# Will this change to a Trainium2 kernel pass its check?

The kernel runs 3 model parts in a row (pe, gru, lumina) on the 8 cores of one Trainium2 chip. It is written with Tile and Bass and kept as a source tree under src/, which a build step joins into one file. The check builds it, runs it in the instruction-level simulator with the race detector on, and compares the outputs with a reference. The source before the change passes.

## The change

~~~diff
--- a/src/common/banks.py
+++ b/src/common/banks.py
@@ -38,9 +38,9 @@
     ("mean", (3, 4), "l_qkv", "l_qkv", ()),
     ("l_v", (6, 7), "l_qkv", "l_qkv", ()),
     ("l_score", (0, 1, 2), "l_att", "l_att", ()),
-    ("l_max", (3, 4, 5), "l_att", "l_att", ()),
+    ("l_max", (3, 4, 6), "l_att", "l_att", ()),
     ("l_out", (3, 4, 5), "l_att", "l_att", ("l_max",)),
-    ("l_row", (6, 7), "l_att", "l_att", ()),
+    ("l_row", (7, 6), "l_att", "l_att", ("l_max",)),
     ("warm_att", (7,), "l_att", "l_att", ("l_row",)),
     ("early", (7,), "l_att", "l_att", ("l_row", "warm_att")),
     ("part", (0, 1, 2, 6), "l_wo", "l_wo", ()),
--- a/src/lumina/attention.py
+++ b/src/lumina/attention.py
@@ -2,7 +2,7 @@
 from src.common.names import ACT, AXIS, P
 from src.lumina.config import HEADS, SCALE, TILES, TOKENS
 BANKS_MAX, BANKS_ROW, BANKS_SCORE, BANKS_OUT = (banks.of(n) for n in ("l_max", "l_row", "l_score", "l_out"))
-def run(k, turns, v, beside, idle):
+def run(k, turns, v, beside, idle, spare):
     nc, sb = k.nc, k.sb
     maxima, rows, probs, done = {}, {}, {}, {}
     turns[2].hold(k.pe)
@@ -17,6 +17,7 @@
     for h in range(HEADS):
         copier = (k.act, k.act, k.dve)[h]
         rows[h] = copier, softmax.max_rows(k, sb.l_m2[:, 2 * h : 2 * h + 2], maxima[h], TILES, ring, sb.l_qa[64:65, h], copier)
+    spare()
     for h in range(HEADS):
         ps = sb.bank(BANKS_SCORE[h])
         k.pe.after(*rows[h])
--- a/src/lumina/layer.py
+++ b/src/lumina/layer.py
@@ -19,8 +19,8 @@
         self.turn = enter.spread_angles(k, self.batch)
     def make(self):
         self.mark = self.turn()
-def weigh_heads(k, turns, v, early):
-    mixed = attention.run(k, turns, v, early.seed, early.make)
+def weigh_heads(k, turns, v, early, spare):
+    mixed = attention.run(k, turns, v, early.seed, early.make, spare)
     early.keep()
     output.partials(k, mixed)
 def middle(k, x, idle, fill):
--- a/src/lumina/plan.py
+++ b/src/lumina/plan.py
@@ -70,7 +70,7 @@
 AFTER_TRUNK = ("l_recv", "l_h2all", "l_rsall", "l_u", "l_bgu", "l_PT", "l_lnr", "l_rl", "l_m2", "l_send", "l_x2", "l_x2b", "l_c", "l_sq2", "l_rstd", "l_h2", "l_hid", "l_sg", "l_y", "l_yn", "g_yT")
 def trunk_use(rows):
     return [row[0] for row in rows if row[0] not in AFTER_TRUNK]
-HEADS_USE = ("k_mats", "k_minus", "pe_y0", "g_hT", "g_w_o", "g_b_o", "g_yT", "l_qa", "l_ka", "l_va", "l_m2", "l_PT", "l_lnr", "l_rl", "l_mix", "l_w_o", "l_send", "l_recv")
+HEADS_USE = ("k_mats", "k_minus", "v_cols", "pe_x2", "pe_y0", "g_hT", "g_w_o", "g_b_o", "g_yT", "l_qa", "l_ka", "l_va", "l_m2", "l_PT", "l_lnr", "l_rl", "l_mix", "l_w_o", "l_send", "l_recv")
 MIDDLE_USE = ("k_mats", "k_eps", "v_cols", "w_dn_last", "pe_hid", "pe_x2", "pe_y0", "pe_y0n", "g_yT", "g_y1", "l_mod", "l_g2", "l_recv", "l_x2", "l_xT", "l_x2b", "l_c", "l_sq2", "l_rstd", "l_h2", "l_h2all", "l_rsall", "l_w_gate", "l_w_up", "l_sh2", "l_bgu")
 TAIL_USE = (
     "k_mats", "l_mod", "l_recv", "l_x2", "l_h2all", "l_rsall", "l_u", "l_bgu", "l_w_gate", "l_w_up", "l_w_down", "l_sg", "l_hid", "l_send", "l_y", "l_yn",
--- a/src/schedule.py
+++ b/src/schedule.py
@@ -41,10 +41,9 @@
         wide_rows, narrow_rows = (0, sb.pe_y0n[:, 0, 0:768], (k.act, wide)), (8, sb.pe_y0n[0:32, 1, 0:768], (k.act, narrow))
         k.x.to_first([y0.pieces(k, wide_rows, narrow_rows), y1.pieces(k, (4, sb.g_y1[0:32, 1], (k.act, last)))])
         turns, v = project.run(k, folded, angles.mark, ones, seventh.some)
-        mlp.output_chunk(k, y, 7, seventh.ps, seventh.mark)
     early = gru.Early(k, g)
     with passage(k, "heads", plan.HEADS_USE):
-        lumina.weigh_heads(k, turns, v, early)
+        lumina.weigh_heads(k, turns, v, early, lambda: mlp.output_chunk(k, y, 7, seventh.ps, seventh.mark))
     shifted = []
     def send_early():
         free = (k.act, k.act.n), (k.dve, k.dve.n)
~~~

## Review

The diff moves mlp.output_chunk for chunk 7 into attention.run through a new argument spare and changes the banks of l_max and l_row. What does attention.run place before and after the spare() call, on which engines and banks?

~~~text
$ cat -n src/lumina/attention.py | sed -n '1,60p'
1	from src.common import banks, softmax
2	from src.common.names import ACT, AXIS, P
3	from src.lumina.config import HEADS, SCALE, TILES, TOKENS
4	BANKS_MAX, BANKS_ROW, BANKS_SCORE, BANKS_OUT = (banks.of(n) for n in ("l_max", "l_row", "l_score", "l_out"))
5	def run(k, turns, v, beside, idle):
6	    nc, sb = k.nc, k.sb
7	    maxima, rows, probs, done = {}, {}, {}, {}
8	    turns[2].hold(k.pe)
9	    k.pe.after(k.act, v)
10	    for h in range(HEADS):
11	        ps = sb.bank(BANKS_MAX[h])
12	        for t in range(TILES):
13	            inst = nc.tensor.matmul(ps[:, t * TOKENS : (t + 1) * TOKENS], lhsT=sb.l_qa[:, h, t * P : (t + 1) * P], rhs=sb.l_ka[:, h], start=True, stop=True)
14	        k.dve.after(k.pe, k.pe.mark(inst))
15	        maxima[h] = k.dve.mark(nc.vector.reduce_max(out=sb.l_m2[:, 2 * h : 2 * h + 2], in_=ps.rearrange("p (t n) -> p t n", t=TILES), axis=AXIS.X))
16	    ring = softmax.Pass(BANKS_ROW)
17	    for h in range(HEADS):
18	        copier = (k.act, k.act, k.dve)[h]
19	        rows[h] = copier, softmax.max_rows(k, sb.l_m2[:, 2 * h : 2 * h + 2], maxima[h], TILES, ring, sb.l_qa[64:65, h], copier)
20	    for h in range(HEADS):
21	        ps = sb.bank(BANKS_SCORE[h])
22	        k.pe.after(*rows[h])
23	        for t in range(TILES):
24	            inst = nc.tensor.matmul(ps[:, t * TOKENS : (t + 1) * TOKENS], lhsT=sb.l_ka[:, h, t * P : (t + 1) * P], rhs=sb.l_qa[:, h], start=True, stop=True)
25	        k.act.after(k.pe, k.pe.mark(inst))
26	        probs[h] = k.act.mark(nc.scalar.activation(out=sb.l_PT[:, h].rearrange("p t n -> p (t n)"), in_=ps, func=ACT.Exp, scale=SCALE))
27	    for h in range(HEADS):
28	        k.pe.after(k.dve, maxima[h])
29	        beside(h)
30	        for t in range(TILES):
31	            done[h] = softmax.value_unit(k, sb.bank(BANKS_OUT[h])[:, 0:TOKENS], sb.l_va[:, t, h], sb.l_PT[:, h, t], probs[h], t == 0, t == TILES - 1)
32	    idle()
33	    mixed = {}
34	    for group in ((0, 1), (2,)):
35	        slot = group[0] // 2
36	        for h in group:
37	            mine, sums = softmax.halves(h == 1)
38	            k.act.after(k.pe, done[h])
39	            inst = softmax.log(k, sb.l_lnr[mine, slot], sb.bank(BANKS_OUT[h])[sums, 0:TOKENS])
40	        k.act.chain(inst)
41	        rows = slice(0, 64 * len(group))
42	        k.dve.after(k.act, k.act.mark(softmax.inverse(k, sb.l_rl[rows, slot], sb.l_lnr[rows, slot])))
43	        for h in group:
44	            mine = softmax.halves(h == 1)[0]
45	            k.dve.after(k.pe, done[h])
46	            mixed[h] = k.dve.mark(nc.vector.tensor_mul(sb.l_mix[mine, h // 2], sb.bank(BANKS_OUT[h])[mine, 0:TOKENS], sb.l_rl[mine, slot]))
47	    return mixed
~~~

The lines show l_max of head h on BANKS_MAX[h], then Pass(BANKS_ROW) for three heads; spare() stands after the three row passes. How does softmax.Pass hand out the banks of l_row, and what does max_rows wait for before it writes one and copies it out?

~~~text
$ cat -n src/common/softmax.py | sed -n '1,60p'
1	from src.common.names import ACT, AXIS, P
2	class Pass:
3	    def __init__(self, banks):
4	        self.banks, self.count, self.written, self.read = banks, 0, {}, {}
5	    def take(self, k):
6	        u = self.count
7	        self.count += 1
8	        if u >= len(self.banks):
9	            k.pe.after(*self.read[u - len(self.banks)])
10	        return u, self.banks[u % len(self.banks)]
11	def max_unit(k, ring, q, keys, k0, n, out):
12	    nc = k.nc
13	    u, bank = ring.take(k)
14	    ps = k.sb.bank(bank, -(-n // 512))
15	    for at in range(0, n, 512):
16	        m = min(512, n - at)
17	        inst = nc.tensor.matmul(ps[:, at : at + m], lhsT=q, rhs=keys[:, k0 + at : k0 + at + m], start=True, stop=True)
18	    ring.written[u] = k.pe.mark(inst)
19	    k.dve.after(k.pe, ring.written[u])
20	    ring.read[u] = (k.dve, k.dve.mark(nc.vector.reduce_max(out=out, in_=ps[:, 0:n], axis=AXIS.X)))
21	def max_rows(k, m, mark, count, ring, q_row, copier):
22	    nc = k.nc
23	    u, bank = ring.take(k)
24	    ps = k.sb.bank(bank)[:, 0 : count * P]
25	    k.pe.after(k.dve, mark)
26	    for i in range(count):
27	        lhs = m[:, i : i + 1].broadcast_to([P, P])
28	        inst = nc.tensor.matmul(ps[:, i * P : (i + 1) * P], lhsT=lhs, rhs=k.sb.k_minus[:, :], start=True, stop=True)
29	    ring.written[u] = k.pe.mark(inst)
30	    copier.after(k.pe, ring.written[u])
31	    copy = nc.scalar.copy if copier is k.act else nc.vector.tensor_copy
32	    ring.read[u] = (copier, copier.mark(copy(q_row, ps[64:65])))
33	    return ring.read[u][1]
34	def score_unit(k, ring, q, keys, n, scale, probs, probs_free):
35	    nc = k.nc
36	    u, bank = ring.take(k)
37	    ps = k.sb.bank(bank)[:, 0 : len(keys) * n].rearrange("p (t n) -> p t n", n=n)
38	    for t, tile in enumerate(keys):
39	        inst = nc.tensor.matmul(ps[:, t], lhsT=tile, rhs=q, start=True, stop=True)
40	    ring.written[u] = k.pe.mark(inst)
41	    k.act.after(k.pe, ring.written[u])
42	    k.act.after(*probs_free)
43	    ring.read[u] = (k.act, k.act.mark(nc.scalar.activation(out=probs, in_=ps, func=ACT.Exp, scale=scale)))
44	    return ring.read[u][1]
45	def value_unit(k, out, values, probs, probs_mark, first, last):
46	    k.pe.after(k.act, probs_mark)
47	    return k.pe.mark(k.nc.tensor.matmul(out, lhsT=values, rhs=probs, start=first, stop=last))
48	def weigh_unit(k, out, values, probs, mark, first, last):
49	    k.pe.after(k.act, mark)
50	    for t in range(out.shape[1]):
51	        inst = k.nc.tensor.matmul(out[:, t], lhsT=probs[:, t * P : (t + 1) * P], rhs=values, start=first and t == 0, stop=last, skip_group_check=True)
52	    return inst
53	def halves(odd):
54	    return (slice(64, 128), slice(0, 64)) if odd else (slice(0, 64), slice(64, 128))
55	def log(k, out, sums):
56	    return k.nc.scalar.activation(out=out, in_=sums, func=ACT.Ln)
57	def inverse(k, out, logs):
58	    return k.nc.scalar.activation(out=out, in_=logs, func=ACT.Exp, scale=-1.0)
~~~

The diff itself changes two rows of the bank table, l_max and l_row. Which tiles name banks 5, 6 and 7 in the phases l_qkv and l_att, and what does the last column of a row mean?

~~~text
$ cat -n src/common/banks.py | sed -n '1,80p'
1	from src.common.stages import STAGES
2	ROWS = (
3	    ("tile", (0, 1), "start", "qkv", ()),
4	    ("q", (2,), "start", "qkv", ()),
5	    ("k", (3,), "start", "qkv", ()),
6	    ("pair", (4, 5), "start", "qkv", ()),
7	    ("v", (6,), "start", "qkv", ()),
8	    ("spare", (7,), "start", "qkv", ()),
9	    ("max", (0, 1, 2), "att", "att", ()),
10	    ("max_first", (1, 2, 3, 4), "att", "att", ("max",)),
11	    ("score", (3, 4, 5), "att", "att", ("max_first",)),
12	    ("out", (6, 7), "att", "att", ()),
13	    ("mod", (5,), "att", "att", ("score",)),
14	    ("own", (1, 2), "att", "att", ("max", "max_first")),
15	    ("wo0", (0,), "att", "att", ("max",)),
16	    ("norm0", (1, 2), "att", "att", ("max", "max_first", "own")),
17	    ("wo1", (0,), "wo", "wo", ()),
18	    ("norm1", (1, 2), "wo", "wo", ()),
19	    ("up0", (3, 4, 0, 1), "wo", "up", ("wo1", "norm1")),
20	    ("wo2", (5,), "wo", "wo", ()),
21	    ("norm2", (6, 7), "wo", "wo", ()),
22	    ("up", (2, 5, 6, 7), "up", "up", ()),
23	    ("down", (0, 1, 2, 3), "down", "down", ()),
24	    ("rows0", (4, 7), "gru_out", "gru_out", ()),
25	    ("gate_rx", (0, 1), "gru", "gru", ()),
26	    ("gate_z", (2, 3), "gru", "gru", ()),
27	    ("gate_h", (4,), "gru", "gru", ()),
28	    ("state", (5, 6), "down", "gru", ()),
29	    ("warm_gru", (7,), "gru", "gru", ()),
30	    ("shift", (7, 3), "gru", "gru", ("gate_z", "warm_gru")),
31	    ("angles", (1,), "gru", "gru", ("gate_rx",)),
32	    ("late", (1, 3), "gru", "gru_out", ("gate_rx", "gate_z", "shift", "angles")),
33	    ("norm_x", (0, 2), "gru_out", "l_in", ()),
34	    ("rows1_late", (5,), "gru_out", "l_in", ()),
35	    ("down_last", (5,), "l_in", "l_qkv", ("rows1_late",)),
36	    ("warm_in", (3,), "l_in", "l_in", ()),
37	    ("pack", (0, 1, 2), "l_qkv", "l_qkv", ()),
38	    ("mean", (3, 4), "l_qkv", "l_qkv", ()),
39	    ("l_v", (6, 7), "l_qkv", "l_qkv", ()),
40	    ("l_score", (0, 1, 2), "l_att", "l_att", ()),
41	    ("l_max", (3, 4, 5), "l_att", "l_att", ()),
42	    ("l_out", (3, 4, 5), "l_att", "l_att", ("l_max",)),
43	    ("l_row", (6, 7), "l_att", "l_att", ()),
44	    ("warm_att", (7,), "l_att", "l_att", ("l_row",)),
45	    ("early", (7,), "l_att", "l_att", ("l_row", "warm_att")),
46	    ("part", (0, 1, 2, 6), "l_wo", "l_wo", ()),
47	    ("sum", (7, 0), "l_wo", "l_wo", ("part",)),
48	    ("rows1_early", (2,), "l_wo", "l_wo", ("part",)),
49	    ("l_norm", (3, 4), "l_wo", "l_wo", ()),
50	    ("warm_wo2", (5,), "l_wo", "l_wo", ()),
51	    ("down_late", (5,), "l_wo", "l_wo", ("warm_wo2",)),
52	    ("shift2", (6,), "l_wo", "l_wo", ("part",)),
53	    ("rows0_late", (6,), "l_wo", "l_wo", ("part", "shift2")),
54	    ("gate", (0, 2), "l_ff", "l_ff", ()),
55	    ("gated", (1, 6), "l_ff", "l_ff", ()),
56	    ("part2", (3, 4, 5, 7), "l_down", "l_down", ()),
57	    ("sum2", (0, 6), "l_down", "l_down", ()),
58	    ("rows2", (1, 2, 3, 4), "l_down", "l_down", ("part2",)),
59	)
60	def checked(rows):
61	    stage, table = STAGES.index, {}
62	    for i, (name, banks, first, last, _) in enumerate(rows):
63	        for other, others, a, b, _ in rows[:i]:
64	            meet = stage(first) <= stage(b) and stage(a) <= stage(last) and set(banks) & set(others)
65	            assert not meet or other in rows[i][4], (other, name)
66	        table[name] = banks
67	    return table
68	TABLE = checked(ROWS)
69	def of(name):
70	    banks = TABLE[name]
71	    return banks[0] if len(banks) == 1 else banks
~~~

Pass.take waits at lines 8 and 9 only from the third unit; max_rows waits for its own head's maximum. Row of head 1 would take bank 6 now, which is the l_max bank of head 2; bank 5 belongs to down_last and l_out. Hazards: bank 6 reader against writer, bank 5 reader against l_out, and v_cols, pe_x2 and queue order. Where are bank, after, mark and hold defined?

~~~text
$ grep -rnE 'def (bank|after|mark|hold|chain|passage|output_chunk|some|seed|make|keep|max_rows)\b|output_chunk|seventh|class Early' src
src/pe/mlp.py:51:def output_chunk(k, y, m, ps, mark):
src/pe/mlp.py:72:        output_chunk(k, y, m, ps, k.pe.mark(inst))
src/pe/mlp.py:80:    def some(self, count=HC):
src/pe/attention.py:91:def keep(k, s, j):
src/gru/output.py:8:    def seed(self, parts=(0, 1)):
src/gru/layer.py:26:    def seed():
src/gru/layer.py:36:class Early:
src/gru/layer.py:39:    def seed(self, i):
src/gru/layer.py:41:    def make(self):
src/gru/layer.py:43:    def keep(self):
src/gru/state.py:45:def keep(k, g, s):
src/schedule.py:36:        seventh = mlp.LateChunk(k, 7, banks.of("down_last"), [(k.act, last)])
src/schedule.py:43:        turns, v = project.run(k, folded, angles.mark, ones, seventh.some)
src/schedule.py:44:        mlp.output_chunk(k, y, 7, seventh.ps, seventh.mark)
src/schedule.py:58:        mlp.output_chunk(k, y, 6, sixth.ps, sixth.mark)
src/common/arena.py:31:    def bank(self, first, count=1):
src/common/sections.py:3:def passage(k, name, uses, rows=(), sends=()):
src/common/lines.py:7:    def mark(self, inst):
src/common/lines.py:11:    def chain(self, inst):
src/common/lines.py:15:    def after(self, line, value):
src/common/rope.py:32:    def hold(self, line):
src/common/softmax.py:21:def max_rows(k, m, mark, count, ring, q_row, copier):
src/lumina/layer.py:20:    def make(self):
src/lumina/project.py:12:def seed(k, fold, tiles):
src/lumina/mod.py:29:def keep(k, mark):
src/lumina/fold.py:46:    def seed(self, out, at, n, turned):
~~~

The grep places after and mark in src/common/lines.py at lines 7 to 15 and output_chunk in src/pe/mlp.py at line 51. What does an after with a mark compile to: a wait for exactly that count, or one for the latest instruction of the other engine?

~~~text
$ cat -n src/common/lines.py | sed -n '1,50p'
1	class Line:
2	    def __init__(self, tc, engine, name):
3	        self.e, self.name = engine, name
4	        self.sem = tc.alloc_semaphore(f"line_{name}")
5	        self.n = 0
6	        self.seen = {}
7	    def mark(self, inst):
8	        inst.then_inc(self.sem, 1)
9	        self.n += 1
10	        return self.n
11	    def chain(self, inst):
12	        value = self.mark(inst)
13	        self.after(self, value)
14	        return value
15	    def after(self, line, value):
16	        if value and self.seen.get(line.name, 0) < value:
17	            self.e.wait_ge(line.sem, value)
18	            self.seen[line.name] = value
19	class Batch:
20	    def __init__(self, tc, name):
21	        self.name, self.sem, self.n = name, tc.alloc_semaphore(f"batch_{name}"), 0
22	    def load(self, engine, out, in_):
23	        engine.dma_start(out=out, in_=in_).then_inc(self.sem, 16)
24	        self.n += 16
25	        return self
26	    def done(self, line):
27	        if line.seen.get(self.name, 0) < self.n:
28	            line.e.wait_ge(self.sem, self.n)
29	            line.seen[self.name] = self.n
~~~

The other open side is the moved call. Which engine reads bank 5 in output_chunk, which tiles does it write, and what does LateChunk.some leave in ps and mark?

~~~text
$ cat -n src/pe/mlp.py | sed -n '46,105p'
46	    return act
47	def move_residual(k, mark, cols):
48	    k.pool.after(k.dve, mark)
49	    bias = k.sb.v_bdls[:, :].unsqueeze(2).broadcast_to([P, KC, cols.stop - cols.start])
50	    k.x2_moved = k.pool.mark(k.nc.gpsimd.tensor_add(k.sb.pe_x2[:, :, cols], k.sb.pe_x2e[:, :, cols], bias))
51	def output_chunk(k, y, m, ps, mark):
52	    k.dve.after(k.pe, mark)
53	    y[m] = k.dve.mark(
54	        k.nc.vector.scalar_tensor_tensor(
55	            out=k.sb.pe_y0[:, m], in0=ps, scalar=vectors.col(k, "pe_ls_m", m), in1=k.sb.pe_x2[:, m], op0=ALU.mult, op1=ALU.add
56	        )
57	    )
58	def down(k, act, follow):
59	    nc, sb = k.nc, k.sb
60	    y = {}
61	    k.dve.after(k.pool, k.x2_moved)
62	    for m in range(NOW):
63	        ps = sb.bank(BANKS_DOWN[m % 4])[:, 0:OWN]
64	        k.pe.after(k.act, act[HC // 2])
65	        k.pe.after(k.dve, y.get(m - 4))
66	        for j in range(HC):
67	            if m == 0:
68	                k.pe.after(k.act, act[j])
69	                if j % 4 == 0:
70	                    k.stream.wait(k.pe, f"w_dn{j // 4}")
71	            inst = nc.tensor.matmul(ps, lhsT=sb.w_dn[:, j, m * P : (m + 1) * P], rhs=sb.pe_hid[:, j], start=(j == 0), stop=(j == HC - 1))
72	        output_chunk(k, y, m, ps, k.pe.mark(inst))
73	        follow(m, y[m])
74	    k.down_done = k.pe.n
75	    return y
76	class LateChunk:
77	    def __init__(self, k, m, bank, free=()):
78	        self.k, self.free, self.next = k, free, 0
79	        self.ps, self.cols = k.sb.bank(bank)[:, 0:OWN], slice((m - NOW) * P, (m - NOW + 1) * P)
80	    def some(self, count=HC):
81	        k = self.k
82	        if not self.next:
83	            k.stream.wait(k.pe, "w_dn_last")
84	            for pair in self.free:
85	                k.pe.after(*pair)
86	        for j in range(self.next, min(self.next + count, HC)):
87	            inst = k.nc.tensor.matmul(self.ps, lhsT=k.sb.w_dn_last[:, j, self.cols], rhs=k.sb.pe_hid[:, j], start=(j == 0), stop=(j == HC - 1), skip_group_check=True)
88	        self.next += count
89	        if self.next >= HC:
90	            self.mark = k.pe.mark(inst)
91	class RowsOf:
92	    def __init__(self, k, y, banks):
93	        self.k, self.y = k, y
94	        self.a, self.b = k.sb.bank_bf(banks[0]), k.sb.bank_bf(banks[1])[0:32]
95	    def turn(self, chunks):
96	        k, sb = self.k, self.k.sb
97	        for m in chunks:
98	            k.pe.after(k.dve, self.y[m])
99	            k.nc.tensor.transpose(self.a[:, m * P : (m + 1) * P], sb.pe_y0[:, m, 0:P], sb.k_ident[:, :])
100	            inst = k.nc.tensor.transpose(self.b[:, m * P : (m + 1) * P], sb.pe_y0[:, m, P:OWN], sb.k_ident[:, :])
101	        self.turned = k.pe.mark(inst)
102	    def copy(self, cols):
103	        k, sb = self.k, self.k.sb
104	        k.act.after(k.pe, self.turned)
105	        wide = k.act.mark(k.nc.scalar.copy(sb.pe_y0n[:, 0, cols], self.a[:, cols]))
~~~

The grep places bank at src/common/arena.py line 31. Does bank hand out a raw view at a fixed place, or a pool tile whose slot Tile's scheduler would guard with waits of its own?

~~~text
$ cat -n src/common/arena.py | sed -n '1,60p'
1	from src.common.names import BF, F32, P
2	from src.common.stages import STAGES
3	FIRST, END = 16512, 229344
4	BANK = 512
5	WIDTH = {BF: 2, F32: 4}
6	def row_bytes(shape, dtype):
7	    n = WIDTH[dtype]
8	    for d in shape[1:]:
9	        n *= d
10	    return n
11	def clash(a, b):
12	    (_, at_a, shape_a, type_a, from_a, to_a), (_, at_b, shape_b, type_b, from_b, to_b) = a, b
13	    bytes_meet = at_a < at_b + row_bytes(shape_b, type_b) and at_b < at_a + row_bytes(shape_a, type_a)
14	    stage = STAGES.index
15	    return bytes_meet and stage(from_a) <= stage(to_b) and stage(from_b) <= stage(to_a)
16	class Arena:
17	    def __init__(self, nc, rows):
18	        self.rows = list(rows)
19	        for i, a in enumerate(self.rows):
20	            assert a[1] % 32 == 0 and FIRST + a[1] + row_bytes(a[2], a[3]) <= END, a
21	            for b in self.rows[:i]:
22	                assert not clash(a, b), (a, b)
23	        self._whole = {}
24	        for name, at, shape, dtype, _, _ in self.rows:
25	            self._whole[name] = nc.alloc_sbuf_tensor_at(name, list(shape), dtype, offset=FIRST + at)
26	            setattr(self, name, self._whole[name])
27	        self._psum = nc.alloc_psum_tensor("psum_banks", [P, 8 * BANK], F32)
28	    def whole(self, names):
29	        shapes = {name: shape for name, _, shape, _, _, _ in self.rows}
30	        return [*(self._whole[n][tuple(slice(None) for _ in shapes[n])] for n in names), self._psum[:, :]]
31	    def bank(self, first, count=1):
32	        return self._psum[:, first * BANK : (first + count) * BANK]
33	    def bank_bf(self, first, count=1):
34	        return self.bank(first, count).bitcast(BF)
~~~

The grep places passage at src/common/sections.py line 3, and the diff adds v_cols and pe_x2 to HEADS_USE. Does a passage take its listed tiles with or without dependencies between the instructions inside it?

~~~text
$ cat -n src/common/sections.py | sed -n '1,60p'
1	from contextlib import contextmanager
2	@contextmanager
3	def passage(k, name, uses, rows=(), sends=()):
4	    lines = (k.pe, k.act, k.dve, k.pool) if uses else ()
5	    done = {(r.got, 1): [r.buf[:, :, :]] for r in rows}
6	    if uses:
7	        fin = k.tc.alloc_semaphore(f"fin_{name}")
8	        done[fin, len(lines)] = [*k.sb.whole(uses), *(r.buf[:, :, :] for r in sends)]
9	    with k.tc.tile_critical(name=name, done=done):
10	        yield
11	        for line in lines:
12	            line.after(line, line.n)
13	            line.e.nop().then_inc(fin, 1)
~~~

Line.after waits for the given count or more, and not at all if a wait for that much was already placed; bank is a raw view, and a passage is one tile_critical section, in whose body Tile adds no waits between the instructions. output_chunk reads bank 5 on DVE after row 2's DVE copy, while l_out of head 2 waits for probs and beside(2). Who uses y[7] around the heads passage in the schedule?

~~~text
$ cat -n src/schedule.py | sed -n '22,80p'
22	        angles.spread(k)
23	        ones, folded, y0_rows = enter.blank(k), fold.Fold(k), mlp.RowsOf(k, y, banks.of("rows0"))
24	        weights = lumina.Late(k)
25	        g, late = gru.run(k, entry, weights.beside, folded, angles.make)
26	        x, free = enter.norm_and_send(k, g, late, lambda: y0_rows.turn(range(3)))
27	        weights.behind()
28	        folded.scale()
29	        folded.weights()
30	        last = rows_of(k, sb.l_xT[:, 0:6], (k.dve, x), banks.of("rows1_late"), sb.g_y1[:, 1], k.act)
31	        y0_rows.turn(range(3, 6))
32	        wide, narrow = y0_rows.copy(slice(0, 768))
33	        for line, mark in free:
34	            k.pe.after(line, mark)
35	        project.seed(k, folded, (0,))
36	        seventh = mlp.LateChunk(k, 7, banks.of("down_last"), [(k.act, last)])
37	        k.pe.after(k.act, narrow)
38	        project.seed(k, folded, (1,))
39	        enter.blank_rows(k)
40	        k.x.arrived(k.pool, "nall")
41	        wide_rows, narrow_rows = (0, sb.pe_y0n[:, 0, 0:768], (k.act, wide)), (8, sb.pe_y0n[0:32, 1, 0:768], (k.act, narrow))
42	        k.x.to_first([y0.pieces(k, wide_rows, narrow_rows), y1.pieces(k, (4, sb.g_y1[0:32, 1], (k.act, last)))])
43	        turns, v = project.run(k, folded, angles.mark, ones, seventh.some)
44	        mlp.output_chunk(k, y, 7, seventh.ps, seventh.mark)
45	    early = gru.Early(k, g)
46	    with passage(k, "heads", plan.HEADS_USE):
47	        lumina.weigh_heads(k, turns, v, early)
48	    shifted = []
49	    def send_early():
50	        free = (k.act, k.act.n), (k.dve, k.dve.n)
51	        mark = early.rows()
52	        shifted.append(mlp_of_lumina.shift_columns(k, free))
53	        k.x.arrived(k.pool, "att1")
54	        k.x.to_first([y1.pieces(k, (0, sb.g_y1[0:64, 0], mark))])
55	    with passage(k, "middle", plan.MIDDLE_USE, (y0, y1), (y0_last,)):
56	        sixth = mlp.LateChunk(k, 6, banks.of("down_late"))
57	        x2 = lumina.middle(k, x, send_early, sixth.some)
58	        mlp.output_chunk(k, y, 6, sixth.ps, sixth.mark)
59	        wide, narrow = mlp.late_rows(k, y, banks.of("rows0_late"))
60	        warm(k, banks.of("warm_wo2"), 5)
61	        k.x.arrived(k.pool, "h2b")
62	        y0_last.spread(k, (0, sb.pe_y0n[:, 0, 768:1024], (k.act, wide)), (8, sb.pe_y0n[0:32, 1, 768:1024], (k.act, narrow)))
63	        for out in (y0, y1):
64	            out.arrived(k, k.sp)
65	        k.x.arrived(k.sp, "h2b")
66	        tables.use(k, tables.SILU)
67	    y0.store(k, k.outs[0], slice(0, 768), (k.nc.sync,) * 2)
68	    y1.store(k, k.outs[1])
69	    with passage(k, "wide", (), (y0_last,)):
70	        y0_last.arrived(k, k.sp)
71	    y0_last.store(k, k.outs[0], slice(768, 1024))
72	    with passage(k, "tail", plan.TAIL_USE, y2[:1], y2[1:]):
73	        mlp_of_lumina.run(k, x2, shifted[0], lambda part, rows, *ready: k.x.to_first([y2[part].pieces(k, (0, rows, *ready))]))
74	        k.x.departed(k.pool, k.x.so_far())
75	        y2[0].arrived(k, k.sp)
76	    y2[0].store(k, k.outs[2], slice(0, 768))
77	    with passage(k, "last", (), y2[1:]):
78	        y2[1].arrived(k, k.sp)
79	    y2[1].store(k, k.outs[2], slice(768, 1536), (k.nc.sync, k.nc.scalar))
~~~

The earlier grep puts class Early at src/gru/layer.py line 36. Does its seed, called as beside(h) once per head before its value matmuls, make PE wait for a DVE count late enough to cover the moved read of bank 5?

~~~text
$ cat -n src/gru/layer.py | sed -n '20,60p'
20	    def chunk(self, c, mark):
21	        if c == 0:
22	            state.first(self.k, self.g, self.small, self.blank)
23	        self.last = mark
24	def run(k, entry, start, fold, angles):
25	    g, late = entry.g, output.Output(k, 2, 1, banks.of("late"))
26	    def seed():
27	        k.pe.after(k.act, fold.rows)
28	        warm(k, banks.of("warm_gru"), 2)
29	        late.seed()
30	    def beside(parts):
31	        return lambda: [part() for part in parts]
32	    fills = {3: (fold.scale, fold.scale), 4: (fold.scale, fold.scale), 5: (fold.scale, fold.keep_shift)}
33	    steps.run(k, g, entry.last, {0: start, 4: beside((angles, fold.shift)), 5: seed}, fills)
34	    tables.use(k, tables.ATTENTION)
35	    return g, late
36	class Early:
37	    def __init__(self, k, g):
38	        self.k, self.g, self.part = k, g, output.Output(k, 0, 2, (banks.of("early"),))
39	    def seed(self, i):
40	        self.part.seed((i,))
41	    def make(self):
42	        self.made = self.part.add(self.g, 0)
43	    def keep(self):
44	        k = self.k
45	        k.act.after(k.pe, self.made)
46	        self.kept = k.act.mark(k.nc.scalar.copy(k.sb.g_yT[:, :, :], self.part.banks[0]))
47	    def rows(self):
48	        k = self.k
49	        return k.act, output.rows(k, k.sb.g_yT[:, :, :], (k.act, self.kept), banks.of("rows1_early"), k.sb.g_y1[:, 0], k.act)
~~~

For the build and the bank overlap, what lifetimes do the arena rows of v_cols, pe_x2 and pe_y0 have, and how large are TILES, TOKENS and OWN, which fix the columns that meet in banks 5 and 6?

~~~text
$ grep -rnE '"(v_cols|pe_x2|pe_y0|l_m2|l_qa)", *[0-9A-Z(]|^(TILES|TOKENS|HEADS|OWN|P|STAGES)\b|TILES.*=|^STAGES|\bOWN\b.* = ' src
src/pe/config.py:2:TOKENS, WIDTH, HIDDEN = 1280, 1024, 4096
src/pe/config.py:4:TILES = TOKENS // P
src/pe/config.py:5:OWN = TOKENS // CORES
src/pe/plan.py:4:X_TILES = W_DN + 45056
src/pe/plan.py:37:    ("pe_x2", A0, (P, 8, 160), F32, "up", "l_wo"),
src/pe/plan.py:50:    ("pe_y0", A0 + 19200, (P, 8, 160), BF, "down", "l_wo"),
src/common/stages.py:1:STAGES = ("start", "qkv", "att", "wo", "up", "down", "gru", "gru_out", "l_in", "l_qkv", "l_att", "l_wo", "l_ff", "l_down", "end")
src/common/names.py:7:P = 128
src/common/vectors.py:6:HEADS = (("lumina_gq", "lumina_g_qn", "lumina_g_qn"), ("lumina_gk", "lumina_g_kn", "lumina_g_kn"), ("lumina_gqk", "lumina_g_qn", "lumina_g_kn"))
src/common/vectors.py:17:    ("v_cols", 2048, (P, P), F32, "start", "end"),
src/lumina/config.py:2:TOKENS, WIDTH, HIDDEN = 256, 1536, 4096
src/lumina/config.py:4:HEADS = 3
src/lumina/config.py:5:TILES = TOKENS // P
src/lumina/config.py:6:OWN = 32
src/lumina/plan.py:46:    ("l_qa", W_DN + 19456, (P, 3, 256), BF, "gru", "l_att"),
src/lumina/plan.py:52:    ("l_m2", V0 + 42496, (P, 6), BF, "l_att", "l_att"),
src/lumina/attention.py:15:        maxima[h] = k.dve.mark(nc.vector.reduce_max(out=sb.l_m2[:, 2 * h : 2 * h + 2], in_=ps.rearrange("p (t n) -> p t n", t=TILES), axis=AXIS.X))
~~~

Early.seed passes to Output.seed; y[7] feeds no line of the heads passage in the printed schedule. The rows give pe_x2 until l_wo and v_cols until end; lumina TILES is 2, so head 2's maximum spans columns 0 to 511 and a row write spans 0 to 255. Does Output.seed at src/gru/output.py line 8 add a DVE wait before l_out of head 2?

~~~text
$ cat -n src/gru/output.py | sed -n '1,40p'
1	from src.common.names import P
2	from src.gru.config import FIRST_BLOCK, KC, SEQ
3	PAIR = 2 * SEQ
4	class Output:
5	    def __init__(self, k, first, pairs, banks):
6	        self.k, self.first, self.pairs, self.n, self.each = k, first, pairs, PAIR * pairs, KC // len(banks)
7	        self.banks = [k.sb.bank(bank)[:, 0 : self.each * self.n].rearrange("p (m t) -> p m t", t=self.n) for bank in banks]
8	    def seed(self, parts=(0, 1)):
9	        k, sb, x0 = self.k, self.k.sb, SEQ * FIRST_BLOCK + PAIR * self.first
10	        chunk = [self.banks[m // self.each][:, m % self.each] for m in range(KC)]
11	        for m in range(KC) if 0 in parts else ():
12	            rhs = sb.pe_y0[:, m, x0 : x0 + self.n]
13	            k.nc.tensor.matmul(chunk[m], lhsT=sb.k_ident[:, :], rhs=rhs, start=m % self.each == 0, stop=False, skip_group_check=True)
14	        for m in range(KC) if 1 in parts else ():
15	            lhs = sb.g_b_o[:, m * P : (m + 1) * P]
16	            k.nc.tensor.matmul(chunk[m], lhsT=lhs, rhs=sb.k_ones[0:1, 0 : self.n], start=False, stop=False, skip_group_check=True)
17	        for i in range(8):
18	            k.stream.wait(k.pe, f"g_w_o{i}")
19	    def add(self, g, i):
20	        k, sb = self.k, self.k.sb
21	        last = 2 * (self.first + self.pairs)
22	        for chunks, line, marks in ((range(4), k.act, g.heads), (range(4, KC), k.dve, g.tails)):
23	            k.pe.after(line, marks[last])
24	            for m in range(self.each):
25	                at = (self.each * i + m) * P
26	                for c in chunks:
27	                    lhs = sb.g_w_o[:, c, at : at + P]
28	                    inst = self.product(i, m, lhs, c)
29	        return k.pe.mark(inst)
30	    def product(self, i, m, lhs, c):
31	        at = 64 * self.first + 48
32	        rhs = self.k.sb.g_hT[:, c].rearrange("p s b -> p (s b)")[:, at : at + 64 * self.pairs - 32]
33	        if self.pairs == 2:
34	            rhs = self.k.sb.g_hT[:, c, 1:5].rearrange("p (i s) b -> p i (s b)", i=2)[:, :, 16:48]
35	        return self.k.nc.tensor.matmul(self.banks[i][:, m], lhsT=lhs, rhs=rhs, start=False, stop=c == KC - 1, skip_group_check=True)
36	def rows(k, x, mark, bank, out, line):
37	    n = x.shape[2]
38	    ps = k.sb.bank_bf(bank)[0:n, 0 : KC * P]
39	    k.pe.after(*mark)
40	    for m in range(KC):
~~~

Output.seed lines 8 to 18 add no DVE wait; they also show that PE reads pe_y0 chunks 0 to KC-1 inside heads, and KC of gru is not printed yet. Bank 6 is decided: row 1 waits for maxima[1], while DVE still reads head 2's maximum. Bank 5 lacks a wait too, and no wait for y[7] stands before the pe_y0 reads. Does the check report a data race?

## Verdict

1. The change puts head 2's l_max on bank 6, reverses l_row to (7, 6), and moves output_chunk for chunk 7 behind the three row units of attention.run. Banks are raw PSUM views (arena.py:31-32); Line.after waits for the given count, not for the other engine's latest mark.
2. Before, l_max held 3, 4, 5 and l_row 6, 7, so no row unit met a maximum. The end of the passage stood between output_chunk and heads.
3. Weightiest: bank 6. Head 2's reduce_max on DVE reads columns 0 to 511 (attention.py:14-15). Row unit 1 takes the second l_row bank, 6. Pass.take waits only from unit 2 (softmax.py:8-9); max_rows waits for maxima[1] (softmax.py:25), a smaller DVE count than maxima[2]. PE then writes columns 0 to 255 with no order to that read. This likely fires.
4. Bank 5: output_chunk reads it on DVE (mlp.py:52-57). l_out of head 2 waits for maxima[2] and probs[2]; that chain goes back to row 2's DVE copy, which precedes spare(). Output.seed adds no DVE wait. Unordered.
5. pe_y0: DVE writes chunk 7, and beside(0) has PE read the KC chunks (output.py:11-13) without waiting for y[7]. KC of gru was not read; 8 is likely, since mlp.py indexes chunk 7 and pe_y0 has 8 chunks. Likely unordered too.
6. Placement: pe_x2 lives to l_wo and v_cols to end, and HEADS_USE now lists both. The waits point to earlier work, so a cycle is unlikely. The check most likely reports a data race.

Forecast: data race.

## The check

~~~text
tile_stack_pe_gru_lumina.py: 47 modules, 2384 lines
E   concourse.bass_interp.WorkerRaceCondition: Worker process crashed during simulation: 1 (exit code 1), 2 (exit code 1), 3 (exit code 1), 4 (exit code 1), 5 (exit code 1), 6 (exit code 1), 7 (exit code 1), 8 (exit code 1)
E   Worker 1 raised bass_rust.PsumBankConflict: PSUM bank conflict (core 0): DVE READ(psum_banks) and the earlier PE WRITE(psum_banks) both use PSUM bank 6, partitions 0-31, and nothing orders them: the earlier instruction is PE instruction #2558 and engine DVE is only synchronized with PE instructions through #2554. Two engines may not access one 2048-byte PSUM bank within the same 32-partition quadrant at the same time, reads included and whether or not their bytes overlap (here partitions 0-127 on PE and 0-127 on DVE): the bank is one single-ported RAM per partition and the hardware does not arbitrate. On trn2 the NEFF runs to completion and NRT reports TRAINIUM_NC_ERROR_TYPE_PSUM_COLLISION (NRT_EXEC_COMPLETED_WITH_ERR, code 1004), a colliding read can return corrupted data and a colliding Activation or DVE write is mostly dropped; measured for every pairing of a PE write, an Activation read or write and a DVE read or write in one block, clean across quadrants and across banks. Order the two with a semaphore wait, or put them on different banks. (neuron-cc's scheduler fences such 
E   Prior Instruction I-5149 :  PE Matmult out=[dt.float32@psum_banks_set+3200:[[4096, 128], [1, 128]]] in=[dt.bfloat16@timed_kernel/k_minus_95_set:[[128, 128], [1, 128]], dt.bfloat16@timed_kernel/l_m2_219_set+3:[[6, 128], [0, 128]]] start_tensor_calc=True stop_tensor_calc=True tile_size=(128, 128) tile_position=(0, 0)  update:S[line_pe]++1 layer=timed_kernel
E   Current Instruction I-5141 : DVE TensorReduce wait:S[line_pe]>=308 out=[dt.bfloat16@timed_kernel/l_m2_219_set+4:[[6, 128], [1, 2]]] in=[dt.float32@psum_banks_set+3072:[[4096, 128], [256, 2], [1, 256]]] op=AluOpType.max axis=AxisListType.X  update:S[line_dve]++1 layer=timed_kernel
E   Prior WRITE AP: PhysicalAccessPattern(ap=[[4096, 128], [1, 128]], offset=3200, dtype=dt.float32, dynamic_ap_info=None, memref='psum_banks', memsetref='psum_banks_set', shape_register=None, bass_ap=None)
E   Current READ AP: PhysicalAccessPattern(ap=[[4096, 128], [256, 2], [1, 256]], offset=3072, dtype=dt.float32, dynamic_ap_info=None, memref='psum_banks', memsetref='psum_banks_set', shape_register=None, bass_ap=None)
E   Prior Instruction Traceback:
E     File "test_sim_stack_pe_gru_lumina.py", line 1161, in test_tile_stack_pe_gru_lumina
E       _rtest()
E     File "test_sim_stack_pe_gru_lumina.py", line 867, in test_tile_stack_pe_gru_lumina
E       _ret = tile_stack_pe_gru_lumina_kernel(tc, ins, outs)
E     File "src/main.py:35, in tile_stack_pe_gru_lumina_kernel
E       schedule__run(k)
E     File "src/schedule.py:15, in schedule__run
E       schedule__stages(k)
E     File "src/schedule.py:46, in schedule__stages
E       lumina_layer__weigh_heads(k, turns, v, early, lambda: pe_mlp__output_chunk(k, y, 7, seventh.ps, seventh.mark))
E     File "src/lumina/layer.py:23, in lumina_layer__weigh_heads
E       mixed = lumina_attention__run(k, turns, v, early.seed, early.make, spare)
E     File "src/lumina/attention.py:19, in lumina_attention__run
E       rows[h] = copier, common_softmax__max_rows(k, sb.l_m2[:, 2 * h : 2 * h + 2], maxima[h], lumina_config__TILES, ring, sb.l_qa[64:65, h], copier)
E     File "src/common/softmax.py:28, in common_softmax__max_rows
E       inst = nc.tensor.matmul(ps[:, i * common_names__P : (i + 1) * common_names__P], lhsT=lhs, rhs=k.sb.k_minus[:, :], start=True, stop=True)
E   Current Instruction Traceback:
E     File "test_sim_stack_pe_gru_lumina.py", line 1161, in test_tile_stack_pe_gru_lumina
E       _rtest()
E     File "test_sim_stack_pe_gru_lumina.py", line 867, in test_tile_stack_pe_gru_lumina
E       _ret = tile_stack_pe_gru_lumina_kernel(tc, ins, outs)
E     File "src/main.py:35, in tile_stack_pe_gru_lumina_kernel
E       schedule__run(k)
E     File "src/schedule.py:15, in schedule__run
E       schedule__stages(k)
E     File "src/schedule.py:46, in schedule__stages
E       lumina_layer__weigh_heads(k, turns, v, early, lambda: pe_mlp__output_chunk(k, y, 7, seventh.ps, seventh.mark))
E     File "src/lumina/layer.py:23, in lumina_layer__weigh_heads
E       mixed = lumina_attention__run(k, turns, v, early.seed, early.make, spare)
E     File "src/lumina/attention.py:15, in lumina_attention__run
E       maxima[h] = k.dve.mark(nc.vector.reduce_max(out=sb.l_m2[:, 2 * h : 2 * h + 2], in_=ps.rearrange("p (t n) -> p t n", t=lumina_config__TILES), axis=common_names__AXIS.X))
E   (The other workers' errors are in this exception's `raised`, and on stderr.)
1 failed
~~~

## Finding the cause

Yes: the race detector names PE's row write and DVE's head 2 maximum on bank 6. Banks 5 and pe_y0 stay open. The bank table put l_v on 6 and 7 before l_att, and attention.run waits on v. Does project.run return a mark that covers the l_v readers, now that l_max of head 2 and row 0 lie there?

~~~text
$ cat -n src/lumina/project.py | sed -n '1,75p'
1	from src.common import banks, consts, norm, rope, vectors
2	from src.common.names import ACT, ALU, P
3	from src.lumina.config import EPS, TOKENS, XC
4	BANKS, BANKS_MEAN, BANKS_V = banks.of("pack"), banks.of("mean"), banks.of("l_v")
5	def packs(k):
6	    sb, low, high = k.sb, slice(0, 64), slice(64, 128)
7	    return (
8	        ("lumina_gq", [(low, sb.l_qa[0:64, 0], k.act), (high, sb.l_qa[0:64, 1], k.act)]),
9	        ("lumina_gqk", [(low, sb.l_qa[0:64, 2], k.act), (high, sb.l_ka[0:64, 0], k.act)]),
10	        ("lumina_gk", [(low, sb.l_ka[0:64, 1], k.act), (high, sb.l_ka[0:64, 2], k.dve)]),
11	    )
12	def seed(k, fold, tiles):
13	    for i in range(3) if 0 in tiles else ():
14	        fold.seed(k.sb.bank(BANKS[i])[:, 0:TOKENS], i * P, P, True)
15	    for t in tiles:
16	        fold.seed(k.sb.bank(BANKS_V[t])[:, 0:192], 384, 192, False)
17	def product(k, i, fold):
18	    nc, sb = k.nc, k.sb
19	    ps = sb.bank(BANKS[i])[:, 0:TOKENS]
20	    for c in range(XC):
21	        k.pe.after(k.dve, fold.folded[0, c])
22	        inst = nc.tensor.matmul(ps, lhsT=sb.l_w_qkv[:, c, i * P : (i + 1) * P], rhs=sb.l_nall[:, :, c], start=False, stop=(c == XC - 1), skip_group_check=True)
23	    raw = k.pe.mark(inst)
24	    k.act.after(k.pe, raw)
25	    return raw, k.act.mark(nc.scalar.activation(out=sb.l_sq[:, i], in_=ps, func=ACT.Square))
26	def head_norm(k, i, raw, square, gain):
27	    nc, sb = k.nc, k.sb
28	    ms = sb.bank(BANKS_MEAN[i % 2])[:, 0:TOKENS]
29	    k.pe.after(k.act, square)
30	    mean = k.pe.mark(nc.tensor.matmul(ms, lhsT=sb.k_head[:, :], rhs=sb.l_sq[:, i], start=True, stop=True))
31	    m = norm.root(k, BANKS_MEAN[i % 2], TOKENS, mean, 1, consts.eps(k, EPS), sb.l_ln[:, i], sb.l_rs[:, i])
32	    k.dve.after(k.pe, raw)
33	    k.dve.after(k.act, m)
34	    return k.dve.mark(nc.vector.scalar_tensor_tensor(out=sb.l_qg[:, i], in0=sb.bank(BANKS[i])[:, 0:TOKENS], scalar=vectors.col(k, gain), in1=sb.l_rs[:, i], op0=ALU.mult, op1=ALU.mult))
35	def values(k, fold, t):
36	    nc, sb = k.nc, k.sb
37	    ps = sb.bank(BANKS_V[t])[:, 0:192]
38	    for c in range(XC):
39	        k.pe.after(k.dve, fold.folded[1, c])
40	        for i in range(4):
41	            rows = ps[32 * i : 32 * i + 32]
42	            inst = nc.tensor.matmul(rows, lhsT=sb.l_nall[:, 4 * t + i, c], rhs=sb.l_w_qkv[:, c, 384:576], start=False, stop=(c == XC - 1), skip_group_check=True)
43	    return k.pe.mark(inst)
44	def keep_values(k, t, mark):
45	    nc, sb = k.nc, k.sb
46	    ps = sb.bank(BANKS_V[t])[:, 0:192]
47	    k.act.after(k.pe, mark)
48	    for head in range(3):
49	        at = 64 * (head % 2)
50	        inst = nc.scalar.copy(sb.l_va[:, t, head, at : at + 64], ps[:, 64 * head : 64 * head + 64])
51	    return k.act.mark(inst)
52	def turn(k, i, mark):
53	    return rope.add(k, mark, BANKS[i], TOKENS, k.sb.l_t1[:, i], k.sb.l_t2[:, i], packs(k)[i][1])
54	def angled(k, i, normed):
55	    sb = k.sb
56	    return rope.products(k, sb.l_qg[:, i], (k.dve, normed), sb.l_cosT[:, :], sb.l_sinT[:, :], sb.l_t1[:, i], sb.l_t2[:, i], None)
57	def run(k, fold, tables, ones, fill):
58	    gains = [gain for gain, _ in packs(k)]
59	    k.dve.after(k.act, tables)
60	    k.act.after(k.pool, ones)
61	    k.x.arrived(k.pe, "nall")
62	    raws, squares, marks, turns = {}, {}, {}, {}
63	    for i in range(2):
64	        raws[i], squares[i] = product(k, i, fold)
65	    marks[0] = angled(k, 0, head_norm(k, 0, raws[0], squares[0], gains[0]))
66	    raws[2], squares[2] = product(k, 2, fold)
67	    marks[1] = angled(k, 1, head_norm(k, 1, raws[1], squares[1], gains[1]))
68	    v0 = values(k, fold, 0)
69	    marks[2] = angled(k, 2, head_norm(k, 2, raws[2], squares[2], gains[2]))
70	    v1 = values(k, fold, 1)
71	    turns[0] = turn(k, 0, marks[0])
72	    fill(8)
73	    turns[1] = turn(k, 1, marks[1])
74	    keep_values(k, 0, v0)
75	    fill(10)
~~~

The bank table gives warm_att bank 7 in l_att beside l_row, which now starts on bank 7. Which lines use warm_att, and which lines read or write pe_y0, whose chunk 7 the change now fills later?

~~~text
$ grep -rnE 'warm_att|pe_y0\b|^SEQ|FIRST_BLOCK =|KC =|KC,|, KC' src
src/pe/norm.py:4:from src.pe.config import CHUNKS, EPS, KC
src/pe/config.py:3:KC = WIDTH // P
src/pe/output.py:4:from src.pe.config import CHUNKS, EPS, FIRST, KC, OWN, WIDTH
src/pe/output.py:54:        k.dve.chain(nc.vector.tensor_mul(self.c, self.bank, self.norm.wide(vectors.col(k, "pe_ls_a", 0, KC))))
src/pe/output.py:59:        self.norm.sums(self.mark, self.rounded, vectors.col(self.k, "pe_g_m", 0, KC))
src/pe/output.py:63:        return self.k.dve, self.norm.finish(self.h2, vectors.col(self.k, "pe_b_m", 0, KC))
src/pe/mlp.py:3:from src.pe.config import FIRST, HIDDEN, KC, OWN
src/pe/mlp.py:49:    bias = k.sb.v_bdls[:, :].unsqueeze(2).broadcast_to([P, KC, cols.stop - cols.start])
src/pe/mlp.py:55:            out=k.sb.pe_y0[:, m], in0=ps, scalar=vectors.col(k, "pe_ls_m", m), in1=k.sb.pe_x2[:, m], op0=ALU.mult, op1=ALU.add
src/pe/mlp.py:99:            k.nc.tensor.transpose(self.a[:, m * P : (m + 1) * P], sb.pe_y0[:, m, 0:P], sb.k_ident[:, :])
src/pe/mlp.py:100:            inst = k.nc.tensor.transpose(self.b[:, m * P : (m + 1) * P], sb.pe_y0[:, m, P:OWN], sb.k_ident[:, :])
src/pe/mlp.py:109:    a, b, cols = sb.bank_bf(bank)[:, 0:n], sb.bank_bf(bank)[0:32, n : 2 * n], slice(NOW * P, KC * P)
src/pe/mlp.py:110:    for m in range(NOW, KC):
src/pe/mlp.py:113:        nc.tensor.transpose(a[:, at], sb.pe_y0[:, m, 0:P], sb.k_ident[:, :])
src/pe/mlp.py:114:        inst = nc.tensor.transpose(b[:, at], sb.pe_y0[:, m, P:OWN], sb.k_ident[:, :])
src/pe/project.py:5:BY_ACT, BY_DVE = range(2), (range(2, 4), range(4, KC))
src/pe/plan.py:50:    ("pe_y0", A0 + 19200, (P, 8, 160), BF, "down", "l_wo"),
src/gru/config.py:3:KC = 6
src/gru/config.py:4:FIRST_BLOCK = 4
src/gru/output.py:2:from src.gru.config import FIRST_BLOCK, KC, SEQ
src/gru/output.py:6:        self.k, self.first, self.pairs, self.n, self.each = k, first, pairs, PAIR * pairs, KC // len(banks)
src/gru/output.py:12:            rhs = sb.pe_y0[:, m, x0 : x0 + self.n]
src/gru/output.py:22:        for chunks, line, marks in ((range(4), k.act, g.heads), (range(4, KC), k.dve, g.tails)):
src/gru/steps.py:4:from src.gru.config import EACH, FIRST_BLOCK, GROUPS, KC, SEQ, STEPS
src/gru/steps.py:21:    calls = [lambda c=c: by_gate(k, sb.pe_y0[:, c, x0 : x0 + 2 * SEQ], sb.g_w_in[:, c], gates, out, c == 0, False) for c in range(KC)]
src/gru/load.py:1:from src.gru.config import EACH, GROUPS, KC, UNIT_ROWS
src/common/banks.py:44:    ("warm_att", (7,), "l_att", "l_att", ("l_row",)),
src/common/banks.py:45:    ("early", (7,), "l_att", "l_att", ("l_row", "warm_att")),
src/lumina/config.py:3:KC, XC = WIDTH // P, 6
src/lumina/output.py:5:from src.lumina.config import EPS, GATE_A, KC, OWN, PARTS, TOKENS, WIDTH
src/lumina/output.py:44:        k, x2_mark, sb.l_x2[:, :, :], total, sb.l_c[:, :, :], sb.l_sq2[:, :, :], sb.l_rstd[:, 1], sb.l_rstd[:, 0], KC, OWN, WIDTH,
src/lumina/mlp.py:4:from src.lumina.config import GATE_M, HC, KC, PARTS, TOKENS
src/lumina/plan.py:73:HEADS_USE = ("k_mats", "k_minus", "v_cols", "pe_x2", "pe_y0", "g_hT", "g_w_o", "g_b_o", "g_yT", "l_qa", "l_ka", "l_va", "l_m2", "l_PT", "l_lnr", "l_rl", "l_mix", "l_w_o", "l_send", "l_recv")
src/lumina/plan.py:74:MIDDLE_USE = ("k_mats", "k_eps", "v_cols", "w_dn_last", "pe_hid", "pe_x2", "pe_y0", "pe_y0n", "g_yT", "g_y1", "l_mod", "l_g2", "l_recv", "l_x2", "l_xT", "l_x2b", "l_c", "l_sq2", "l_rstd", "l_h2", "l_h2all", "l_rsall", "l_w_gate", "l_w_up", "l_sh2", "l_bgu")
src/lumina/mod.py:3:from src.lumina.config import GAIN_A, GAIN_M, KC, SHIFT_A, SHIFT_M
src/lumina/mod.py:10:    cond = vectors.col(k, "lumina_cond", 0, KC)
src/lumina/mod.py:39:    nc.vector.tensor_copy(sb.l_sh[:, :], vector(k, SHIFT_A, 0, KC))
src/lumina/mod.py:40:    nc.vector.tensor_copy(sb.l_sh2[:, :], vector(k, SHIFT_M, 0, KC))
src/lumina/mod.py:41:    nc.vector.tensor_scalar_add(sb.l_g1[:, :], vector(k, GAIN_A, 0, KC), 1.0)
src/lumina/mod.py:42:    return k.dve.mark(nc.vector.tensor_scalar_add(sb.l_g2[:, :], vector(k, GAIN_M, 0, KC), 1.0))
(41 lines in all)
~~~

The first lines stop before the return, so v is still undecided. src/gru/config.py:3 gives KC as 6, so Output.seed reads chunks 0 to 5 of pe_y0 and that hazard is closed. No source line beyond the bank table uses warm_att among the printed 40. Does v come from keep_values(k, 1, v1), the last reader of banks 6 and 7?

~~~text
$ cat -n src/lumina/project.py | sed -n '71,90p'
71	    turns[0] = turn(k, 0, marks[0])
72	    fill(8)
73	    turns[1] = turn(k, 1, marks[1])
74	    keep_values(k, 0, v0)
75	    fill(10)
76	    turns[2] = turn(k, 2, marks[2])
77	    fill(14)
78	    return turns, keep_values(k, 1, v1)
~~~

For bank 5 the order lies in the loop with beside(h) in attention.py. Where else do softmax.Pass or max_rows come into use, so that a wait set in attention.py leaves the other callers as they are?

~~~text
$ grep -rnE 'softmax\.(Pass|max_rows)|spare\b|attention\.run' src
src/pe/norm.py:30:def turn(k, s, t, banks, spare, idle):
src/pe/norm.py:33:    warm(k, spare, idle)
src/pe/layer.py:56:    attention.run(k, projected, s, after_maxes, read)
src/pe/project.py:4:BANK_Q, BANK_K, BANKS_TURN, BANK_V, BANK_SPARE = (banks.of(n) for n in ("q", "k", "pair", "v", "spare"))
src/pe/attention.py:16:        self.narrow, self.wide, self.wide_first = (softmax.Pass(slots) for slots in (BANKS_NARROW, BANKS_WIDE, BANKS_FIRST))
src/pe/attention.py:17:        self.score_ring, self.early_ring = softmax.Pass(BANKS_SCORE), softmax.Pass(BANKS_EARLY)
src/pe/attention.py:44:        s.rows[job] = k.act, softmax.max_rows(k, m, marks[0], tiles, s.narrow, sb.pe_qa[64:65, h, t0 : t0 + n], k.act)
src/common/banks.py:8:    ("spare", (7,), "start", "qkv", ()),
src/lumina/layer.py:22:def weigh_heads(k, turns, v, early, spare):
src/lumina/layer.py:23:    mixed = attention.run(k, turns, v, early.seed, early.make, spare)
src/lumina/attention.py:5:def run(k, turns, v, beside, idle, spare):
src/lumina/attention.py:16:    ring = softmax.Pass(BANKS_ROW)
src/lumina/attention.py:19:        rows[h] = copier, softmax.max_rows(k, sb.l_m2[:, 2 * h : 2 * h + 2], maxima[h], TILES, ring, sb.l_qa[64:65, h], copier)
src/lumina/attention.py:20:    spare()
~~~

Project.py:78 returns the mark of keep_values for tile 1, which follows tile 0's on ACT, so v covers banks 6 and 7; max_rows has another caller in src/pe/attention.py:44, which favours waits in the lumina loop. Two orders are missing: bank 6 and bank 5. Does the kernel pass with one PE wait on DVE for each?

The message names PSUM bank 6: DVE's reduce_max of head 2 (lumina/attention.py:15) against PE's row matmul (softmax.py:28). The change put l_max of head 2 on bank 6 (banks.py:41) and, as l_row is now (7, 6), row unit 1 on the same bank. Pass.take adds a wait only from unit 2 on, and unit 1 waits for maxima[1], one DVE mark below maxima[2], so PE may write while DVE still reads. A second gap of the change lies in bank 5: output_chunk reads it on DVE after row 2's copy, and l_out of head 2 writes it after waits that end at that copy. The cure is a wait for maxima[2] before row unit 1 and a wait for the DVE count after spare() before the value matmuls.

~~~diff
--- a/src/lumina/attention.py
+++ b/src/lumina/attention.py
@@ -16,8 +16,11 @@
     ring = softmax.Pass(BANKS_ROW)
     for h in range(HEADS):
         copier = (k.act, k.act, k.dve)[h]
+        if h == 1:
+            k.pe.after(k.dve, maxima[2])
         rows[h] = copier, softmax.max_rows(k, sb.l_m2[:, 2 * h : 2 * h + 2], maxima[h], TILES, ring, sb.l_qa[64:65, h], copier)
     spare()
+    spared = k.dve.n
     for h in range(HEADS):
         ps = sb.bank(BANKS_SCORE[h])
         k.pe.after(*rows[h])
@@ -26,7 +29,7 @@
         k.act.after(k.pe, k.pe.mark(inst))
         probs[h] = k.act.mark(nc.scalar.activation(out=sb.l_PT[:, h].rearrange("p t n -> p (t n)"), in_=ps, func=ACT.Exp, scale=SCALE))
     for h in range(HEADS):
-        k.pe.after(k.dve, maxima[h])
+        k.pe.after(k.dve, spared)
         beside(h)
         for t in range(TILES):
             done[h] = softmax.value_unit(k, sb.bank(BANKS_OUT[h])[:, 0:TOKENS], sb.l_va[:, t, h], sb.l_PT[:, h, t], probs[h], t == 0, t == TILES - 1)
~~~

The check most likely passes. Row unit 1 writes bank 6 after head 2's maximum has been read, and l_out of head 2 writes bank 5 after chunk 7 has been read. No cycle is likely, since both waits are for DVE work that needs earlier PE marks; the remaining doubt is an access of the heads passage that was not read.

~~~text
tile_stack_pe_gru_lumina.py: 47 modules, 2387 lines
Relative error of output 0 in the simulator: 2.944e-03
Relative error of output 1 in the simulator: 4.072e-03
Relative error of output 2 in the simulator: 4.547e-03
1 passed
~~~

The fix was run again with one part left out at a time (lines of the changed kernel):
- src/lumina/attention.py:19: needed; without it: E   concourse.bass_interp.WorkerRaceCondition: Worker process crashed during simulation: 1 (exit code 1), 2 (exit code 1), 3 (exit code 1), 4 (exit code 1), 5 (exit code 1), 6 (exit code 1), 7 (exit c
- src/lumina/attention.py:21: needed; without it: E   NameError: name 'spared' is not defined
- src/lumina/attention.py:29: needed; without it: E   concourse.bass_interp.WorkerRaceCondition: Worker process crashed during simulation: 1 (exit code 1), 2 (exit code 1), 3 (exit code 1), 4 (exit code 1), 5 (exit code 1), 6 (exit code 1), 7 (exit c

## Why

The change places head 2's l_max on PSUM bank 6 and, with l_row as (7, 6), row unit 1 there too. In softmax.py, Pass.take adds no wait before unit 2, and max_rows waits for maxima[1], an earlier DVE mark than maxima[2]. The first check reported PE's row matmul against DVE's reduce_max on bank 6. Moving output_chunk into attention.run also left its DVE read of bank 5 unordered with head 2's l_out write. With both waits the check passed; leaving out either gave a WorkerRaceCondition. Those cut-off messages name no bank, so bank 5 rests on the source lines.

With row unit 1 and head 2's maximum both on bank 6, a wait for maxima[1] failed and one for maxima[2] held; before the change no row unit of attention.run shared a bank with a maximum.

Read before the verdict: src/lumina/attention.py:1-60, src/common/softmax.py:1-60, src/common/banks.py:1-80, src/common/lines.py:1-50, src/pe/mlp.py:46-105, src/common/arena.py:1-60, src/common/sections.py:1-60, src/schedule.py:22-80, src/gru/layer.py:20-60, src/gru/output.py:1-40.
